# Will this change to a Trainium2 kernel pass its check?

The kernel runs 3 model parts in a row (whispd, granmoe, helium) on the 8 cores of one Trainium2 chip. It is written with Tile and Bass and kept as a source tree under src/, which a build step joins into one file. The check builds it, runs it in the instruction-level simulator with the race detector on, and compares the outputs with a reference. The source before the change passes.

## The change

~~~diff
--- a/src/common/exchange.py
+++ b/src/common/exchange.py
@@ -6,6 +6,8 @@
 class Exchange:
     def __init__(self, k, cc, dsts):
         self.k, self.cc, self.dsts = k, cc, dsts
+    def meet(self):
+        self.cc.wait_entry_barrier(synchronizes=self.dsts)
     def broadcast(self, name, src, hold=False, **pattern):
         [dst], sems = self.dsts, self.cc.sems
         inc = self.cc.remote_dma_broadcast_einops(dst, src, remote_sem=sems[ARRIVED], local_sem=sems[SENT], **pattern)
--- a/src/granmoe/loads.py
+++ b/src/granmoe/loads.py
@@ -1,4 +1,4 @@
-from src.common.stream import Gate, Load
+from src.common.stream import Gate, Load, pieces
 def loads(k, parts):
     names = {"g": "gate", "u": "up", "d": "down"}
     for part in parts.split():
@@ -6,7 +6,7 @@
             yield Gate(part[1:-1])
             continue
         src = k.ins[f"granmoe_w_{names[part[0]]}"][int(part[1]), :, :].rearrange("(k p) f -> p k f", p=128)
-        yield Load("w" + part, src)
+        yield from pieces("w" + part, src)
 def gates(k):
     yield Load("gates", k.ins["granmoe_gates"][:, :])
 
--- a/src/helium/plan.py
+++ b/src/helium/plan.py
@@ -6,15 +6,15 @@
     Buf("hwk", (128, DT, E), BF16, "g_in", "h_qkv"),
     Buf("hwv", (128, DT, E), BF16, "g_in", "h_qkv"),
     Buf("hwo", (128, DT, OUT), BF16, "g_in", "h_out"),
-    Buf("kpast", (PAST, B, E), BF16, "w_mix1", "g_mix"),
+    Buf("kpast", (PAST, B, E), BF16, "g_in", "g_mix"),
     Buf("vpast", (PAST, B, E), BF16, "g_in", "h_attn"),
     Buf("kT", (E, B, PAST), BF16, "g_mix", "h_attn"),
     Buf("trig", (2, 64), BF16, "w_in", "g_exp"),
-    Buf("trig2", (2, 128), BF16, "w_down", "w_down"),
-    Buf("trig_col", (128, 2), F32, "w_down", "w_down"),
-    Buf("swap", (128, 128), F32, "w_down", "w_down"),
-    Buf("turn", (128, 128), F32, "w_down", "h_qkv"),
-    Buf("ones_f", (128, 128), F32, "w_down", "h_attn"),
+    Buf("trig2", (2, 128), BF16, "w_sum", "w_sum"),
+    Buf("trig_col", (128, 2), F32, "w_sum", "w_sum"),
+    Buf("swap", (128, 128), F32, "w_sum", "w_sum"),
+    Buf("turn", (128, 128), F32, "w_sum", "h_qkv"),
+    Buf("ones_f", (128, 128), F32, "w_sum", "h_attn"),
     Buf("hx", (128, UNIQUE, B), BF16, "h_in", "h_out"),
     Buf("hxg", (128, DT, N), BF16, "h_in", "h_qkv"),
     Buf("hsq", (128, UNIQUE, B), BF16, "h_in", "h_in"),
--- a/src/schedule.py
+++ b/src/schedule.py
@@ -17,15 +17,13 @@
     return [*small, *plan.BUFS, *gplan.BUFS, *hplan.BUFS]
 def loads(k):
     yield from wloads.loads(k)
-    yield Gate("mix1")
-    yield from hloads.past(k, "k")
-    yield Gate("keys")
     yield from wloads.second(k)
     for group in hconfig.VECTORS:
         yield from vectors.loads(k, group)
     yield from gloads.gates(k)
     yield from hloads.trig(k)
-    yield from gloads.loads(k, "g0 u0 [mix2] d0 g1 u1 d1 [low] g2 u2 d2 g3 u3 d3")
+    yield from gloads.loads(k, "g0 u0 d0 g1 u1 d1 g2 u2 d2 g3 u3 d3")
+    yield from hloads.past(k, "k")
     yield from hloads.weights(k, "qkv")
     yield from hloads.past(k, "v")
     yield from hloads.weights(k, "o")
@@ -49,7 +47,6 @@
     for m in ("mix1", "mix2"):
         g.memset(k[m][64:, 1, :], 0.0)
     memory.twice(k)
-    enter.residual(k)
 def self_attention(k, bg):
     with opened(k, k["rx1"][:]) as x:
         late_setup(k)
@@ -59,58 +56,61 @@
         self_attn.run(k, bg)
         k.stage("w_mix1")
         x.gather("mix1", k["mix1"][:], "R p a t -> S p R a t")
-def cross_attention(k, bg):
-    keys, values = ([part(k, j) for j in range(2)] for part in (memory.key_parts, memory.value_parts))
-    with opened(k, *keys[1], *values[1], stream="pair", sends=2) as pair:
-        bg.step(4)
-        pair.to_pair(*keys, memory.ENGINES, 0)
+    enter.residual(k)
+def cross_attention(k, bg, pair, keys, values):
+    bg.step(4)
+    pair.to_pair(*keys, memory.ENGINES, 0)
+    k.vec.widen(wconfig.VECTORS[2], 6)
+    warm.run(k, 8, 6)
+    qkv.clear_queries(k, "cq")
+    k.nc.gpsimd.memset(k["pT2"][:, :, 96:], 0.0)
+    def fill():
+        bg.drain()
         pair.pair_sent("keys", keys[0], memory.ENGINES, 0)
-        k.vec.widen(wconfig.VECTORS[2], 6)
-        qkv.clear_queries(k, "cq")
-        def fill():
-            bg.drain()
-            pair.to_pair(*values, memory.ENGINES, 1)
-        k.stage("w_out1")
-        out_proj.run(k, "rx1", "woA", "woB", "xb1", "x_1", "h2", "h2T", "whispd_g_c", "whispd_b_c", fill)
+        pair.to_pair(*values, memory.ENGINES, 1)
+    k.stage("w_out1")
+    out_proj.run(k, "rx1", "woA", "woB", "xb1", "x_1", "h2", "h2T", "whispd_g_c", "whispd_b_c", fill)
     with opened(k, k["rx2"][:]) as x:
         k.stage("w_cq")
-        k.nc.gpsimd.memset(k["pT2"][:, :, 96:], 0.0)
         cross_attn.queries(k)
-        cross_attn.residual(k)
-        select.run(k)
         k.stage("w_cross")
         cross_attn.run(k)
         pair.pair_sent("values", values[0], memory.ENGINES, 1)
         k.stage("w_mix2")
         x.gather("mix2", k["mix2"][:], "R p a t -> S p R a t")
+    cross_attn.residual(k)
+    ffn.residual(k)
     warm.run(k, 14, 6)
 def feed_forward(k):
     with opened(k, k["rx3"][:]) as x:
         k.stage("w_out2")
-        out_proj.run(k, "rx2", "wcoA", "wcoB", "xb2", "x_2", "h3", "h3T", "whispd_g_m", "whispd_b_m", lambda: warm.run(k, 12, 6))
-        k.nc.scalar.preload_act_table(ACT.Gelu_apprx_tanh)
+        gelu = lambda: k.nc.scalar.preload_act_table(ACT.Gelu_apprx_tanh)
+        out_proj.run(k, "rx2", "wcoA", "wcoB", "xb2", "x_2", "h3", "h3T", "whispd_g_m", "whispd_b_m", lambda: warm.run(k, 12, 6), gelu)
         k.stage("w_up")
         ffn.up(k)
         k.nc.scalar.preload_act_table_set(norms.TABLES)
         k.stage("w_down")
-        k.vec.widen(hconfig.VECTORS[0], 0)
-        rope.make(k, 1)
         ffn.down(k)
         k.stage("w_sum")
         x.gather("low", k["part"][:LOW, :], "R p d -> S p R d")
     with opened(k, k["rx3b"][:], stream="side") as x:
         x.gather("high", k["part"][LOW:, :], "R p d -> S p R d")
-    warm.run(k, 18, 2)
+    select.run(k)
+    k.vec.widen(hconfig.VECTORS[0], 0)
+    rope.make(k, 1)
+    warm.run(k, 16, 2)
 def whispd(k):
     bg = Background(memory.units(k))
-    warm.run(k, 3, 7)
-    found = enter.stats(k)
-    k.stream.advance()
-    enter.run(k, *found)
-    bg.step(3)
-    k.vec.widen(wconfig.VECTORS[1], 4)
+    keys, values = ([part(k, j) for j in range(2)] for part in (memory.key_parts, memory.value_parts))
+    with opened(k, *keys[1], *values[1], stream="pair", sends=2) as pair:
+        warm.run(k, 3, 7)
+        found = enter.stats(k)
+        k.stream.advance()
+        enter.run(k, *found)
+        k.vec.widen(wconfig.VECTORS[1], 4)
+        pair.meet()
     self_attention(k, bg)
-    cross_attention(k, bg)
+    cross_attention(k, bg, pair, keys, values)
     feed_forward(k)
 def granmoe(k):
     with opened(k, k["rx5"][:]) as x:
--- a/src/whispd/ffn.py
+++ b/src/whispd/ffn.py
@@ -1,14 +1,16 @@
 from src.common.dt import ACT, ALU, F32
 from src.common.gemm import chain
-from src.whispd.config import HALF, KT
+from src.whispd.config import GROUPS, HALF, KT
+QUARTER = 1 / GROUPS
+def residual(k):
+    k.nc.gpsimd.tensor_scalar(k["bdown_row"][:], k["bdown_row"][:], QUARTER, None, ALU.mult)
 def up(k):
     nc = k.nc
     for m in range(KT):
         ps = k.banks.tile(m, (128, HALF), F32, "up_ps")
         chain(k, ps[:], ((k["wup"][:, c, m * 128:(m + 1) * 128], k["h3T"][:, c, :]) for c in range(KT)))
         nc.scalar.activation(k["hidT"][:, m, :], ps[:], ACT.Gelu_apprx_tanh, bias=k.vec.col("whispd_b_up", m))
-    nc.gpsimd.tensor_tensor(k["xb3"][:], k["x_2"][:], k["bdown_row"][:], ALU.add)
-    nc.gpsimd.tensor_scalar(k["xb3"][:], k["xb3"][:], 0.25, None, ALU.mult)
+    nc.vector.scalar_tensor_tensor(k["xb3"][:], k["x_2"][:], QUARTER, k["bdown_row"][:], ALU.mult, ALU.add)
 def down(k):
     for n in range(2):
         cols = slice(n * 384, (n + 1) * 384)
--- a/src/whispd/loads.py
+++ b/src/whispd/loads.py
@@ -17,13 +17,13 @@
     yield Load("x2", x[:2 * LOW, :].rearrange("(i t) d -> t i d", i=2), slice(0, LOW))
     yield Load("x2", x[2 * LOW:, :].rearrange("(i t) d -> t i d", i=2), slice(LOW, HALF))
     yield from vectors.loads(k, inward)
+    yield Load("wq", wide(w["q"]))
     yield Gate("x")
-    yield Load("mem0", mem[:, :3, :])
-    for n in "qk":
-        yield Load(f"w{n}", wide(w[n]))
+    yield Load("wk", wide(w["k"]))
     yield from vectors.loads(k, qk)
     yield Load("wv", wide(w["v"]))
     yield row(k, "v", 1)
+    yield Load("mem0", mem[:, :3, :])
     yield Load("wck", wide(w["ck"]))
     yield Load("mem1", mem[:, 3:, :])
     yield row(k, "o", HALF)
--- a/src/whispd/out_proj.py
+++ b/src/whispd/out_proj.py
@@ -5,7 +5,7 @@
 from src.common.gemm import chain
 from src.whispd.config import D, GROUPS, HALF, LN_EPS
 from src.whispd.enter import turn
-def run(k, rx, wA, wB, residual, x, h, hT, gain, bias, fill):
+def run(k, rx, wA, wB, residual, x, h, hT, gain, bias, fill, normed=lambda: None):
     mine = k[rx][:].rearrange("p (g h) a t -> p h g a t", h=2)[:, bass.ds(k.ids.pe % 2, 1), :, :, :]
     mine = mine.rearrange("p o g a t -> p (o g) a t")
     stats = k.small.tile([HALF, 2, 6], F32, name=f"st_{x}")
@@ -19,7 +19,8 @@
         chain(k, ps[:], pairs)
         k.nc.vector.tensor_tensor(k[x][:, cols], ps[:], k[residual][:, cols], ALU.add)
         norms.row_stats(k, k[x][:, cols], 1, stats, n)
+    norms.center(k, k[h][:], k[x][:], stats[:], mv[:], rstd[:], eps(k, LN_EPS, HALF))
+    normed()
     fill()
-    norms.center(k, k[h][:], k[x][:], stats[:], mv[:], rstd[:], eps(k, LN_EPS, HALF))
     turn(k, [k[h]], k[hT], gain, bias, (2, 3), HALF, "c")
 
--- a/src/whispd/plan.py
+++ b/src/whispd/plan.py
@@ -21,7 +21,7 @@
     Buf("woB", (64, 4, D), BF16, "w_in", "w_out1"),
     *[Buf(n, (HALF, D), BF16, "w_in", "w_up") for n in ("bo_row", "bco_row", "bdown_row")],
     Buf("xb1", (HALF, D), F32, "w_in", "w_out1"),
-    Buf("x_1", (HALF, D), F32, "w_out1", "w_cq"),
+    Buf("x_1", (HALF, D), F32, "w_out1", "w_mix2"),
     Buf("h2", (HALF, D), BF16, "w_out1", "w_out1"),
     Buf("h2T", (128, KT, HALF), BF16, "w_out1", "w_cq"),
     *[Buf(n, (128, KT, COLS), BF16, "w_in", {"wcq": "w_cq", "wck": "w_out1", "wcv": "w_cross"}[n]) for n in ("wcq", "wck", "wcv")],
@@ -40,7 +40,7 @@
     Buf("rx2", (128, 8, 2, HALF), BF16, "w_in", "w_out2"),
     Buf("wcoA", (128, 4, D), BF16, "w_in", "w_out2"),
     Buf("wcoB", (64, 4, D), BF16, "w_in", "w_out2"),
-    Buf("xb2", (HALF, D), F32, "w_cq", "w_out2"),
+    Buf("xb2", (HALF, D), F32, "w_mix2", "w_out2"),
     Buf("x_2", (HALF, D), F32, "w_out2", "w_up"),
     Buf("h3", (HALF, D), BF16, "w_out2", "w_out2"),
     Buf("h3T", (128, KT, HALF), BF16, "w_out2", "w_up"),
--- a/src/whispd/self_attn.py
+++ b/src/whispd/self_attn.py
@@ -27,7 +27,7 @@
     mx = k.small.tile([HALF, 3], F32, name="max1")
     for h in range(3):
         scores(k, h, mx)
-    bg.step()
+    bg.step(2)
     weights(k, 0)
     weights(k, 1)
     bg.step()
~~~

## Review

The diff moves the opening of the "pair" exchange to the start of whispd, adds pair.meet, changes bg.step counts and reorders several residual calls in src/schedule.py. Which statements surround these hunks, and what does late_setup do in the order of the old file?

~~~text
$ cat -n src/schedule.py | sed -n '1,80p'
1	from concourse.mybir import EngineType
2	from src.common import consts, ids, norms, stream, vectors, warm
3	from src.common.background import Background
4	from src.common.dt import ACT
5	from src.common.exchange import opened
6	from src.common.stream import Gate
7	from src.granmoe import config as gconfig, enter as genter, experts, loads as gloads, plan as gplan, result as gresult, select
8	from src.helium import attn, config as hconfig, enter as henter, loads as hloads, out, past, plan as hplan, qkv as hqkv, rope
9	from src.whispd import config as wconfig, cross_attn, enter, ffn, loads as wloads, masks, memory, out_proj, plan, qkv, result, self_attn
10	from src.whispd.config import LOW
11	STAGES = ["w_in", "w_qkv", "w_self", "w_mix1", "w_out1", "w_cq", "w_cross", "w_mix2", "w_out2", "w_up", "w_down", "w_sum",
12	          "g_in", "g_exp", "g_mix", "h_in", "h_qkv", "h_attn", "h_mix", "h_out", "end"]
13	GROUPS = [*wconfig.VECTORS, *hconfig.VECTORS]
14	SHARDS = {**wconfig.SHARDS, **gconfig.SHARDS, **hconfig.SHARDS}
15	def bufs():
16	    small = [*consts.bufs("w_in", "end"), *ids.bufs("w_in", "end"), *vectors.bufs(GROUPS, "w_in", "h_in")]
17	    return [*small, *plan.BUFS, *gplan.BUFS, *hplan.BUFS]
18	def loads(k):
19	    yield from wloads.loads(k)
20	    yield Gate("mix1")
21	    yield from hloads.past(k, "k")
22	    yield Gate("keys")
23	    yield from wloads.second(k)
24	    for group in hconfig.VECTORS:
25	        yield from vectors.loads(k, group)
26	    yield from gloads.gates(k)
27	    yield from hloads.trig(k)
28	    yield from gloads.loads(k, "g0 u0 [mix2] d0 g1 u1 d1 [low] g2 u2 d2 g3 u3 d3")
29	    yield from hloads.weights(k, "qkv")
30	    yield from hloads.past(k, "v")
31	    yield from hloads.weights(k, "o")
32	def setup(k):
33	    k.ids = ids.Ids(k.nc)
34	    k.vec = vectors.Vectors(k, GROUPS)
35	    k.stream = stream.Stream(k, loads(k))
36	    k.stage("w_in")
37	    k.nc.scalar.preload_act_table_set(norms.TABLES)
38	    consts.make(k)
39	    ids.load(k)
40	    k.vec.widen(wconfig.VECTORS[0])
41	def late_setup(k):
42	    g = k.nc.gpsimd
43	    masks.run(k)
44	    qkv.clear_queries(k, "q")
45	    g.memset(k["kB"][64:, :], 0.0)
46	    qkv.set_ones(k, k["v1"])
47	    g.memset(k["pT1"][:, :, 96:], 0.0)
48	    qkv.set_ones(k, k["cv0"])
49	    for m in ("mix1", "mix2"):
50	        g.memset(k[m][64:, 1, :], 0.0)
51	    memory.twice(k)
52	    enter.residual(k)
53	def self_attention(k, bg):
54	    with opened(k, k["rx1"][:]) as x:
55	        late_setup(k)
56	        k.stage("w_qkv")
57	        qkv.run(k)
58	        k.stage("w_self")
59	        self_attn.run(k, bg)
60	        k.stage("w_mix1")
61	        x.gather("mix1", k["mix1"][:], "R p a t -> S p R a t")
62	def cross_attention(k, bg):
63	    keys, values = ([part(k, j) for j in range(2)] for part in (memory.key_parts, memory.value_parts))
64	    with opened(k, *keys[1], *values[1], stream="pair", sends=2) as pair:
65	        bg.step(4)
66	        pair.to_pair(*keys, memory.ENGINES, 0)
67	        pair.pair_sent("keys", keys[0], memory.ENGINES, 0)
68	        k.vec.widen(wconfig.VECTORS[2], 6)
69	        qkv.clear_queries(k, "cq")
70	        def fill():
71	            bg.drain()
72	            pair.to_pair(*values, memory.ENGINES, 1)
73	        k.stage("w_out1")
74	        out_proj.run(k, "rx1", "woA", "woB", "xb1", "x_1", "h2", "h2T", "whispd_g_c", "whispd_b_c", fill)
75	    with opened(k, k["rx2"][:]) as x:
76	        k.stage("w_cq")
77	        k.nc.gpsimd.memset(k["pT2"][:, :, 96:], 0.0)
78	        cross_attn.queries(k)
79	        cross_attn.residual(k)
80	        select.run(k)
~~~

Lines 62-74 of src/schedule.py show the old pair exchange opened in cross_attention, which whispd calls after self_attention, with step(4) ahead of to_pair, and lines 41-52 list late_setup. How do opened, to_pair, pair_sent and gather in src/common/exchange.py, which the diff extends with meet, order the remote writes, barriers and semaphores?

~~~text
$ cat -n src/common/exchange.py | sed -n '1,75p'
1	from contextlib import contextmanager
2	from concourse import bass, mybir
3	from concourse.replica_groups import get_hbm_peer
4	from src.common.dt import GROUP
5	ARRIVED, SENT = range(2)
6	class Exchange:
7	    def __init__(self, k, cc, dsts):
8	        self.k, self.cc, self.dsts = k, cc, dsts
9	    def broadcast(self, name, src, hold=False, **pattern):
10	        [dst], sems = self.dsts, self.cc.sems
11	        inc = self.cc.remote_dma_broadcast_einops(dst, src, remote_sem=sems[ARRIVED], local_sem=sems[SENT], **pattern)
12	        own = self.k.nc.gpsimd.remote_dma_broadcast_local_sem_inc
13	        self.k.marks[name] = self.cc.wait_inc(sems[SENT], own, acquire_for_writing=[src], block_collective=True)
14	        self.cc.wait_inc(sems[ARRIVED], inc, acquire=[dst], block_collective=hold)
15	    def gather(self, name, src, pattern, hold=False):
16	        self.broadcast(name, src, hold, repeat=pattern)
17	    def scatter(self, name, src, pattern, hold=False):
18	        self.broadcast(name, src, hold, rearrange=pattern)
19	    def to_pair(self, srcs, dsts, engines, turn):
20	        sems = self.cc.sems[2 * turn:2 * turn + 2]
21	        for arm in self.k.tc.SwitchCoreId([mybir.EngineType.Pool], n=128):
22	            peer = get_hbm_peer(arm.pa)
23	            self.cc.remote_dma_fused([
24	                bass.RemoteDMATransfer(
25	                    dma_engine_mask=mask & peer.peer_dma_mask,
26	                    srcs=[src],
27	                    dsts=[bass.Dst(dst, rid=peer.peer_routing_id, pnc=peer.peer_pid, write_sem=sems[ARRIVED].sem)],
28	                )
29	                for dst, src, mask in zip(dsts, srcs, engines, strict=True)
30	            ], local_sem=sems[SENT])
31	        self.cc.wait_inc(sems[ARRIVED], sum(e.bit_count() for e in engines), acquire=dsts)
32	    def pair_sent(self, name, srcs, engines, turn):
33	        n = sum(e.bit_count() for e in engines)
34	        self.k.marks[name] = self.cc.wait_inc(self.cc.sems[2 * turn + SENT], n, acquire_for_writing=srcs, block_collective=True)
35	@contextmanager
36	def opened(k, *dsts, stream=None, sends=1):
37	    with k.tc.collective(replica_groups=GROUP, shared_outs=list(dsts), sems=2 * sends, stream=stream) as cc:
38	        yield Exchange(k, cc, list(dsts))
~~~

Lines 36-38 of src/common/exchange.py show opened yielding inside k.tc.collective, while the diff calls to_pair and pair_sent after that with block has closed. Where does the library define collective, its exit, wait_entry_barrier and remote_dma_fused?

~~~text
$ grep -rnE 'def collective|wait_entry_barrier|def remote_dma_fused|entry_barrier|block_collective|class .*Collective' lib/concourse
(library or docs, not printed)
~~~

The grep placed class TileCollectiveContext at line 603 of lib/concourse/tile.py, wait_entry_barrier at 1200 and _entry_barrier_wait_once at 1416, and printed no definition of the with block's exit. What do the class notes from line 603 demand of a send slot, its semaphores and sends made after the block has closed?

~~~text
$ cat -n lib/concourse/tile.py | sed -n '603,682p'
(library or docs, not printed)
~~~

Lines 603-682 of lib/concourse/tile.py say that a collective's ready signal, transfers and remote-wait markers are kept in program order on Pool's queue, as are the same instructions of each later collective that shares its barrier semaphores, and that with local_sem= Tile tracks nothing about a send's completion; they do not cover the exit. From memory.key_parts, memory.units and memory.twice in the diff: which bytes does each part send and land in, and which unit writes them?

~~~text
$ cat -n src/whispd/memory.py | sed -n '1,75p'
1	from src.common import transpose
2	from src.common.dt import ACT, BF16, F32
3	from src.common.gemm import chain
4	from src.whispd.config import COLS, E, KT
5	from src.whispd.qkv import make_values
6	TILES = 6
7	RING = (4, 5, 6, 7)
8	def turn(k, i, bank):
9	    t = k.banks.tile(bank, (128, KT, 128), BF16, "memT_ps")
10	    transpose.blocks(k, t, k[f"mem{i // 3}"][:, i % 3, :], range(KT), 128)
11	    out = k["memT"][:, :, i * 128:(i + 1) * 128]
12	    (k.nc.scalar.copy if i < 4 else k.nc.vector.tensor_copy)(out, t[:])
13	def keys(k, n, part, bank):
14	    cols = slice(n * 384, (n + 1) * 384)
15	    ps = k.banks.tile(bank, (128, 384), F32, "ck_ps")
16	    if part == 0:
17	        chain(k, ps[:], ((k["wck"][:, c, 0:128], k["memT"][:, c, cols]) for c in range(KT)))
18	        k.nc.scalar.activation(k["ckA0"][:, cols], ps[:], ACT.Identity, bias=k.vec.col("whispd_b_ck"))
19	    else:
20	        chain(k, ps[:], ((k["wck2"][:, c, :], k["memT"][:, c, cols]) for c in range(KT)))
21	        k.nc.scalar.activation(k["ckB0"][:, cols], ps[:], ACT.Identity, bias=k["bck2"][:])
22	def twice(k):
23	    for j in range(2):
24	        k.nc.gpsimd.tensor_copy(k["wck2"][:, :, 64 * j:64 * j + 64], k["wck"][:, :, 128:COLS])
25	    k.nc.gpsimd.tensor_copy(k["bck2"][0:64, :], k.vec.col("whispd_b_ck", 1, 64))
26	    k.nc.gpsimd.tensor_copy(k["bck2"][64:128, :], k.vec.col("whispd_b_ck", 1, 64))
27	def values(k, i, bank):
28	    ps = k.banks.tile(bank, (128, COLS), F32, "cv_ps")
29	    make_values(k, ps[:], [k["memT"][:, c, i * 128:(i + 1) * 128] for c in range(KT)], k["wcv"], k["bcv_row"])
30	    k.nc.scalar.copy(k["cv0"][:, i, :, :E], ps[:].rearrange("p (h e) -> p h e", e=E))
31	def units(k):
32	    ring = 0
33	    for n in range(2):
34	        for i in range(3 * n, 3 * n + 3):
35	            turn(k, i, RING[ring % 4])
36	            ring += 1
37	            yield
38	        for part in range(2):
39	            keys(k, n, part, RING[ring % 4])
40	            ring += 1
41	            yield
42	    for i in range(TILES):
43	        values(k, i, RING[ring % 4])
44	        ring += 1
45	        yield
46	ENGINES = (0x00FF, 0xFF00)
47	def key_parts(k, j):
48	    return [k[f"ck{n}{j}"][:] for n in "AB"]
49	def value_parts(k, j):
50	    return [k[f"cv{j}"][:, s, :, :] for s in (slice(0, 3), slice(3, 6))]
~~~

src/whispd/memory.py lines 31-41, with lines 13-21, show that the ninth unit writes the last half of ckA0 and the tenth that of ckB0, the tiles which lines 47-48 name as the key sources; the six value units follow. The diff drops step(3) in whispd and changes one step to step(2) in src/whispd/self_attn.py. How many units does self_attn.run advance in total?

~~~text
$ cat -n src/whispd/self_attn.py | sed -n '1,60p'
1	from src.common import softmax, warm
2	from src.common.dt import F32
3	from src.whispd.config import HALF, SCALE
4	from src.whispd.mix import divide, turn
5	from src.whispd.qkv import V
6	def keys(k, h):
7	    return k["kB" if h == 2 else "kA"]
8	def scores(k, h, mx):
9	    ps = k.banks.tile(h, (HALF, 2 * HALF), F32, "s1_ps")
10	    k.nc.tensor.matmul(ps[:], k["ident"][:HALF, :HALF], k["mask"][:].rearrange("p i t -> p (i t)"), start=True, stop=False)
11	    k.nc.tensor.matmul(ps[:], k[f"q{h}"][:], keys(k, h)[:], start=False, stop=True)
12	    softmax.row_max(k, mx[:, h:h + 1], ps[:])
13	    softmax.neg_diag(k, k["diag1"][:, h, :], mx[:, h:h + 1], HALF)
14	def weights(k, h):
15	    st = k.banks.tile(h, (HALF, 2, HALF), F32, "st1_ps")
16	    k.nc.tensor.matmul(st[:], k["ident"][:HALF, :HALF], k["maskT"][:], start=True, stop=False)
17	    softmax.shift(k, st[:], k["diag1"][:, h:h + 1, :].to_broadcast([HALF, 2, HALF]), HALF, start=False)
18	    for i in range(2):
19	        k.nc.tensor.matmul(st[:, i, :], keys(k, h)[:, i * HALF:(i + 1) * HALF], k[f"q{h}"][:], start=False, stop=i == 1)
20	    softmax.exp(k, k["pT1"][:, 2 * h:2 * h + 2, :HALF], st[:], SCALE)
21	def mix(k, h, bank):
22	    pv = k.banks.tile(bank, (128, V), F32, "pv1_ps")
23	    for i in range(2):
24	        k.nc.tensor.matmul(pv[:], k["pT1"][:, 2 * h + i, :], k["v1"][:, i, h, :], start=i == 0, stop=i == 1)
25	    divide(k, k["mixn1"], pv, h)
26	def run(k, bg):
27	    mx = k.small.tile([HALF, 3], F32, name="max1")
28	    for h in range(3):
29	        scores(k, h, mx)
30	    bg.step()
31	    weights(k, 0)
32	    weights(k, 1)
33	    bg.step()
34	    mix(k, 0, 3)
35	    weights(k, 2)
36	    mix(k, 1, 0)
37	    bg.step()
38	    mix(k, 2, 1)
39	    warm.run(k, 2, 4)
40	    turn(k, k["mix1"], k["mixn1"], (3, 2))
~~~

Lines 30, 33 and 37 of src/whispd/self_attn.py give three steps, so old calls ask 3+3+4=10 and new ones 4+4=8, two short of the tenth unit if step counts units. What do Background.step and drain do, does anything else under src advance bg, and where else do ckA, ckB and cv appear?

~~~text
$ grep -rnE '\bbg\b|Background|def (step|drain)|next\(|ck[AB{]|"cv[01{]|f"cv|f"ck|islice' src
src/schedule.py:3:from src.common.background import Background
src/schedule.py:48:    qkv.set_ones(k, k["cv0"])
src/schedule.py:53:def self_attention(k, bg):
src/schedule.py:59:        self_attn.run(k, bg)
src/schedule.py:62:def cross_attention(k, bg):
src/schedule.py:65:        bg.step(4)
src/schedule.py:71:            bg.drain()
src/schedule.py:105:    bg = Background(memory.units(k))
src/schedule.py:110:    bg.step(3)
src/schedule.py:112:    self_attention(k, bg)
src/schedule.py:113:    cross_attention(k, bg)
src/common/background.py:1:class Background:
src/common/background.py:4:    def step(self, count=1):
src/common/background.py:6:            next(self.units, None)
src/common/background.py:7:    def drain(self):
src/whispd/cross_attn.py:14:    return k[f"ck{'B' if h == 2 else 'A'}{j}"][:, at:at + n]
src/whispd/cross_attn.py:44:            k.nc.tensor.matmul(self.pv[:, h, :], k["pT2"][:, 12 * h + i, :], k[f"cv{i // 6}"][:, i % 6, h, :], start=i == 0, stop=i == 11)
src/whispd/plan.py:33:    *[Buf(f"{n}{i}", (128, S // 2), BF16, "w_in", "w_cross") for n in ("ckA", "ckB") for i in range(2)],
src/whispd/plan.py:34:    *[Buf(f"cv{i}", (128, 6, HEADS, E + 1), BF16, "w_in", "w_cross") for i in range(2)],
src/whispd/memory.py:18:        k.nc.scalar.activation(k["ckA0"][:, cols], ps[:], ACT.Identity, bias=k.vec.col("whispd_b_ck"))
src/whispd/memory.py:21:        k.nc.scalar.activation(k["ckB0"][:, cols], ps[:], ACT.Identity, bias=k["bck2"][:])
src/whispd/memory.py:30:    k.nc.scalar.copy(k["cv0"][:, i, :, :E], ps[:].rearrange("p (h e) -> p h e", e=E))
src/whispd/memory.py:48:    return [k[f"ck{n}{j}"][:] for n in "AB"]
src/whispd/memory.py:50:    return [k[f"cv{j}"][:, s, :, :] for s in (slice(0, 3), slice(3, 6))]
src/whispd/self_attn.py:26:def run(k, bg):
src/whispd/self_attn.py:30:    bg.step()
src/whispd/self_attn.py:33:    bg.step()
src/whispd/self_attn.py:37:    bg.step()
~~~

The printed list shows no advance of bg besides lines 65, 71 and 110 of src/schedule.py and 30, 33, 37 of self_attn.py, and next(self.units, None) sits in step; so with the changed counts, 8 units in place of 10, lines 18 and 21 of memory.py have not written the second column half at to_pair. How do the libraries treat a read of unwritten SBUF, and by which component?

~~~text
$ grep -rnE '(raise|Error|def|class|#|\").*([Uu]ninit|[Uu]nwritten|never written|not been written|[Rr]ead before)' lib/concourse
(library or docs, not printed)
~~~

The grep pointed to lib/concourse/bass_interp_rust.pyi lines 462-465, where the simulator has a check, on by default, that raises for unwritten bytes or another tensor's bytes. It did not show a build-time check. When does that check act beside the race detector, and does the stub name remote DMA reads?

~~~text
$ cat -n lib/concourse/bass_interp_rust.pyi | sed -n '435,500p'
(library or docs, not printed)
~~~

Lines 461-463 of bass_interp_rust.pyi describe a check, on by default, that raises when a read meets unwritten bytes or another tensor's; those lines do not name remote DMA or the detector's timing. For to_pair called after its with block: how do remote_dma_fused and wait_entry_barrier, placed at 1141 and 1200 of tile.py by an earlier grep, treat sources and the barrier?

~~~text
$ cat -n lib/concourse/tile.py | sed -n '1141,1216p'
(library or docs, not printed)
~~~

Lines 1160-1198 of lib/concourse/tile.py hold assertions on destinations and on sources read from another core, then issue the send with the result of _entry_barrier_wait_once; these lines themselves hold no test for a closed block and no test of source contents. In lib/concourse/bass_interp.py, does the path of a remote DMA's source read reach the unwritten-byte check, and can the race detector report first?

~~~text
$ grep -rnE 'shadow_mem|ShadowMemory|check_uninitialized|read_or_write|RaceDetector\(|race_detector\.(check|record|finish)|def .*remote_dma|def .*rdma' lib/concourse/bass_interp.py
(library or docs, not printed)
~~~

The bass_interp.py grep printed no ordering between the race detector and the unwritten-byte check, and no source-read path, so that question stays open. The diff drains the remaining units inside the fill passed to out_proj.run. In src/whispd/out_proj.py, which work stands ahead of fill, and hence ahead of the late writes to ckA0 and ckB0?

~~~text
$ cat -n src/whispd/out_proj.py | sed -n '1,26p'
1	from concourse import bass
2	from src.common import norms
3	from src.common.consts import eps
4	from src.common.dt import ALU, F32
5	from src.common.gemm import chain
6	from src.whispd.config import D, GROUPS, HALF, LN_EPS
7	from src.whispd.enter import turn
8	def run(k, rx, wA, wB, residual, x, h, hT, gain, bias, fill):
9	    mine = k[rx][:].rearrange("p (g h) a t -> p h g a t", h=2)[:, bass.ds(k.ids.pe % 2, 1), :, :, :]
10	    mine = mine.rearrange("p o g a t -> p (o g) a t")
11	    stats = k.small.tile([HALF, 2, 6], F32, name=f"st_{x}")
12	    mv = k.small.tile([HALF, 2], F32, name=f"mv_{x}")
13	    rstd = k.small.tile([HALF, 1], F32, name=f"rs_{x}")
14	    for n in range(2):
15	        cols = slice(n * 384, (n + 1) * 384)
16	        ps = k.banks.tile(n, (HALF, 384), F32, "o_ps")
17	        pairs = [(mine[:, g, 0, :], k[wA][:, g, cols]) for g in range(GROUPS)]
18	        pairs += [(mine[0:64, g, 1, :], k[wB][:, g, cols]) for g in range(GROUPS)]
19	        chain(k, ps[:], pairs)
20	        k.nc.vector.tensor_tensor(k[x][:, cols], ps[:], k[residual][:, cols], ALU.add)
21	        norms.row_stats(k, k[x][:, cols], 1, stats, n)
22	    fill()
23	    norms.center(k, k[h][:], k[x][:], stats[:], mv[:], rstd[:], eps(k, LN_EPS, HALF))
24	    turn(k, [k[h]], k[hT], gain, bias, (2, 3), HALF, "c")
~~~

Lines 14-22 of out_proj.py show that fill comes after both projection chains, which read rx1. Do the two units short, 8 against the 10 that the key send needs, surface as a read of unwritten columns in the changed kernel?

## Verdict

1. The change drops bg.step(3) (src/schedule.py line 110) and turns line 30 of src/whispd/self_attn.py into step(2). Before: 3 + (1+1+1) + 4 = 10 units ahead of to_pair. Now: (2+1+1) + 4 = 8.
2. In src/whispd/memory.py lines 31-41, units 1-5 are three turns and two keys, 6-8 three turns, 9-10 the keys with n=1. Lines 14, 18 and 21 make these the writers of columns 384 to 767 of ckA0 and ckB0. The bg grep over src shows no other advance except drain.
3. to_pair sends the whole of ckA0 and ckB0 (lines 47-48), width S // 2 in src/whispd/plan.py line 33. The missing columns come from drain in fill, after the rx1 projections (src/whispd/out_proj.py lines 14-22).
4. By default the simulator raises on a read of unwritten bytes (bass_interp_rust.pyi lines 461-463), so the send likely fails there: bad read. The send's local_sem slot counts its completion, but Tile tracks nothing about it (tile.py lines 632-639), so the late writes may also race with the send; that is open but likely comes later.
5. Still open: the barrier and exit of the pair block, although lines 1160-1198 of tile.py hold no closed-block test; the removed gates and the added pieces; the w_sum buffers; the moved residuals on Pool. None was read through; each weighs less than step 2.

Forecast: bad read.

## The check

~~~text
tile_stack_whispd_granmoe_helium.py: 47 modules, 1317 lines
E   concourse.bass_interp.WorkerFailure: Worker process crashed during simulation: 3 (exit code 1), 4 (exit code 1), 5 (exit code 1)
E   Worker 3 raised RuntimeError: Attempt to read data for sbuf tensor ckA0_144 (id: 15) accessed memory that's partially uninitialized [len(self.mem_ids) = 180]
E   caused by RuntimeError: in instruction I-600: OpDebugInfo(OpDebugInfoData { op_name: None, tensorizer_id: None, filename: Some("tile_stack_whispd_granmoe_helium.py"), lineno: Some(122), bass_funcname: Some("common_exchange__Exchange.to_pair"), kernel_name: Some("test_tile_stack_whispd_granmoe_helium:timed_kernel"), 
E   (The other workers' errors are in this exception's `raised`, and on stderr.)
1 failed
~~~

## Finding the cause

The run answered that the columns are read unwritten: ckA0 is partially uninitialized in instruction I-600 of Exchange.to_pair. In the changed source, which lines now advance bg or issue the key send?

~~~text
$ grep -rnE 'bg\.(step|drain)|pair\.(meet|to_pair|pair_sent)|memory\.units' src
src/schedule.py:61:    bg.step(4)
src/schedule.py:62:    pair.to_pair(*keys, memory.ENGINES, 0)
src/schedule.py:68:        bg.drain()
src/schedule.py:69:        pair.pair_sent("keys", keys[0], memory.ENGINES, 0)
src/schedule.py:70:        pair.to_pair(*values, memory.ENGINES, 1)
src/schedule.py:78:        pair.pair_sent("values", values[0], memory.ENGINES, 1)
src/schedule.py:103:    bg = Background(memory.units(k))
src/schedule.py:111:        pair.meet()
src/whispd/self_attn.py:30:    bg.step(2)
src/whispd/self_attn.py:33:    bg.step()
src/whispd/self_attn.py:37:    bg.step()
~~~

The grep showed that line 61 of src/schedule.py is the last advance before the key send at line 62; the others are lines 30, 33 and 37 of self_attn.py and drain at line 68. Does a count of 6 at line 61, giving 2+1+1+6 = 10, let the changed kernel pass?

The message names ckA0, partially uninitialized when Exchange.to_pair reads it as the source of the key send (src/schedule.py line 62). Units 9 and 10 of memory.units, keys with n=1, write columns 384 to 767 of ckA0 and ckB0 (src/whispd/memory.py lines 14, 18, 21). The change removed bg.step(3) from whispd and added one step at line 30 of src/whispd/self_attn.py, without raising the count at line 61 of src/schedule.py. The units ahead of the send are therefore 2+1+1+4 = 8 in place of 3+1+1+1+4 = 10. The two missing units are emitted by bg.drain at line 68, after the send. The cure is to advance six units at line 61, so that both key halves are written before the send.

~~~diff
--- a/src/schedule.py
+++ b/src/schedule.py
@@ -58,7 +58,7 @@
         x.gather("mix1", k["mix1"][:], "R p a t -> S p R a t")
     enter.residual(k)
 def cross_attention(k, bg, pair, keys, values):
-    bg.step(4)
+    bg.step(6)
     pair.to_pair(*keys, memory.ENGINES, 0)
     k.vec.widen(wconfig.VECTORS[2], 6)
     warm.run(k, 8, 6)
~~~

The kernel likely builds and passes: ten units come before to_pair, so Tile orders the send behind all writes of ckA0 and ckB0, and drain then emits the six value units alone. A residual risk is another fault in the change that the first error hid.

~~~text
tile_stack_whispd_granmoe_helium.py: 47 modules, 1317 lines
Relative error of output 0 in the simulator: 4.667e-03
Relative error of output 1 in the simulator: 4.865e-03
Relative error of output 2 in the simulator: 5.770e-03
1 passed
~~~

## Why

In src/whispd/memory.py, unit 9 of the generator writes columns 384 to 767 of ckA0 and unit 10 those of ckB0, the two sources of the key send. The change dropped bg.step(3) from whispd and added one step in src/whispd/self_attn.py, so 2+1+1+4 = 8 units came before to_pair in src/schedule.py, and bg.drain emitted units 9 and 10 after it. The run stopped in Exchange.to_pair with ckA0 partially uninitialized. Raising bg.step(4) to bg.step(6), with nothing else altered, let the kernel pass. Whether the late writes would also have raced with the send, the runs do not isolate.

In these runs the key send failed with eight units emitted ahead of it and held with ten, counted as 3+1+1+1+4 before the change and 2+1+1+6 in the version that passed.

Read before the verdict: src/schedule.py:1-80, src/common/exchange.py:1-75, lib/concourse/tile.py:603-682, src/whispd/memory.py:1-75, src/whispd/self_attn.py:1-60, lib/concourse/bass_interp_rust.pyi:435-500, lib/concourse/tile.py:1141-1216, src/whispd/out_proj.py:1-26.
